# Will this change to a Trainium2 kernel pass its check?

The kernel runs 3 model parts in a row (granite350, mixerl, yuan) on the 8 cores of one Trainium2 chip. It is written with Tile and Bass and kept as a source tree under src/, which a build step joins into one file. The check builds it, runs it in the instruction-level simulator with the race detector on, and compares the outputs with a reference. The source before the change passes.

## The change

~~~diff
--- a/src/granite350/mlp.py
+++ b/src/granite350/mlp.py
@@ -103,7 +103,7 @@
 def output(S, nc, k, e):
     m, own = k.g, rows(e, True)
     k.y0_ready = []
-    for n, (line, eng) in enumerate(((S.dve, nc.vector), (S.pool, nc.gpsimd))):
+    for n, (line, eng) in enumerate((((S.dve, nc.vector), (S.pool, nc.gpsimd))[e], (S.pool, nc.gpsimd))):
         half = slice(512 * n, 512 * n + 512)
         k.y0_ready.append((line, line.settle(eng.tensor_tensor(m.y0[own, half], m.got[own, half], m.x1[own, half], op=ALU.add))))
         S.leave(line, m.y0, m.got, m.x1)
--- a/src/mixerl/channels.py
+++ b/src/mixerl/channels.py
@@ -51,12 +51,12 @@
 def first(S, nc, k):
     m, c, ar = k.m, k.consts, k.arena
     k.hT_ready = {}
-    scaled = yuan_fold.scale(S, nc, k, range(4, 8))
     for j in C.FIRST:
         came, power = factor(S, nc, k, j)
         S.pe.wait(S.dve, came)
         warm.keep(S, nc, k, 5, 10)
         turn(S, nc, k, j, norm(S, nc, k, j, power))
+    scaled = yuan_fold.scale(S, nc, k, range(4, 8))
     normed = norm(S, nc, k, 2, factor(S, nc, k, 2)[1])
     S.dve.wait(S.act, scaled)
     yuan_fold.add(S, nc, k, range(4, 8))
--- a/src/mixerl/order.py
+++ b/src/mixerl/order.py
@@ -16,14 +16,13 @@
         mlp.late_up(S, nc, k)
         S.pool.mark(nc.gpsimd.tensor_copy(k.consts.ident32[:], k.consts.ident[:]))
         S.leave(S.pool, k.consts.ident, k.consts.ident32)
-    k.stream.batch("y_in011", sent=(m.hn, g.y0))
+    k.stream.batch("y_in010", sent=(m.hn, g.y0))
     with section("mixer_tokens") as S:
         tokens.run(S, nc, k)
     for out, src in zip(m.x2full, m.x2b):
         ex.gather_rows(out, src)
     with section("granite_late_down") as S:
         mlp.late_down(S, nc, k)
-    ex.pair((g.got[mlp.rows(mlp.LATE, True), :], g.part[mlp.rows(mlp.LATE, False), :]))
     warm.waiting(k, 5, 20)
     k.stream.batch("y_in111", sent=m.x2b)
     with section("mixer_channels") as S:
@@ -32,11 +31,11 @@
         ex.scatter(m.got[j], m.part[j])
     with section("mixer_last") as S:
         channels.last(S, nc, k)
-        mlp.output(S, nc, k, mlp.LATE)
         yuan_fold.add(S, nc, k, (2, 3))
     with section("mixer_output") as S:
         output.first(S, nc, k)
     ex.send(m.y1[0][:], m.y1o[0][:], repeat="R p t f -> S p t R f")
+    ex.pair((g.got[mlp.rows(mlp.LATE, True), :], g.part[mlp.rows(mlp.LATE, False), :]))
     k.stream.batch("y_down1", sent=m.y1o[0:1])
     with section("yuan_fold") as S:
         yuan_fold.run(S, nc, k, range(8, 11))
--- a/src/setup.py
+++ b/src/setup.py
@@ -34,9 +34,8 @@
     granite_plan.loads_down(k.stream, k.w)
     yuan_plan.loads_in(k.stream, yw, ((0, 0, 0), (0, 0, 1)))
     mixer_plan.loads(k.stream, mw, "m_tok")
-    yuan_plan.loads_in(k.stream, yw, ((0, 1, 0),))
     mixer_plan.loads(k.stream, mw, "m_down")
-    yuan_plan.loads_in(k.stream, yw, ((0, 1, 1), *((1, g, h) for g in range(2) for h in range(2))))
+    yuan_plan.loads_in(k.stream, yw, ((0, 1, 0), (0, 1, 1), *((1, g, h) for g in range(2) for h in range(2))))
     yuan_plan.loads_down(k.stream, yw)
     k.beats = Beats(tc)
     k.sems = {n: tc.alloc_semaphore(f"in_{n}") for n in ("x", "cos", "sin", "gains", "late", "last", "rows", *k.rows)}
--- a/src/yuan/order.py
+++ b/src/yuan/order.py
@@ -1,3 +1,4 @@
+from src.granite350 import mlp
 from src.mixerl import channels
 from src.mixerl import output as mixer_output
 from src.yuan import config as C
@@ -9,6 +10,8 @@
         hidden.run(S, nc, k)
         for h in range(2):
             hidden.down(S, nc, k, 0, h, first=True)
+    with section("granite_late_output") as S:
+        mlp.output(S, nc, k, mlp.LATE)
     ex.gather(y.y0[:], k.g.y0[:])
     part(k, 0)
     part(k, 1)
~~~

## Review

The diff moves mlp.output for LATE from the section mixer_last into a new section of src/yuan/order.py, moves the pair exchange that fills g.got behind ex.send, and puts both halves of output on one engine line for one e. The question here is what src/granite350/mlp.py does in output, rows and late_down, and which waits stand around m.got, m.x1 and m.y0.

~~~text
$ cat -n src/granite350/mlp.py | sed -n '1,80p'
1	from src.common import transpose
2	from src.common.matmul import accumulate
3	from src.common.types import ACT, ALU, BF
4	from src.granite350 import config as C
5	EARLY, LATE = 0, 1
6	BANKS = dict(w_gate=(0, 1), w_up=(2, 3), flip=(4, 5), down=(6, 7))
7	def rows(e, own):
8	    a = 64 * (e if own else 1 - e)
9	    return slice(a, a + 64)
10	def factors(S, nc, k):
11	    small, fr = k.g.small, k.g.fr
12	    S.dve.settle(nc.vector.tensor_copy(small[:, 8:10], k.r2.broadcast_to((128, 2))))
13	    for e in (EARLY, LATE):
14	        last = nc.vector.tensor_copy(small[rows(e, False), 8 + e : 9 + e], fr[rows(e, False), :])
15	    k.factors_ready = S.dve.mark(last)
16	    S.leave(S.dve, fr, small)
17	def factor(k, e):
18	    return k.g.small[:, 8 + e : 9 + e]
19	def products(S, nc, k, e, name, ready=()):
20	    x, marks = k.g.xT[e], []
21	    for h in range(2):
22	        w = k.stream.tiles[f"{name}{h}"]
23	        if ready:
24	            S.pe.wait(S.dve, ready[h])
25	        for n in range(2):
26	            pairs = [(x[:, 4 * h + i, :], w[:, i, 512 * n : 512 * n + 512]) for i in range(4)]
27	            marks.append(accumulate(S, nc, k.arena.bank(BANKS[name][n]), pairs, first=h == 0, last=h == 1))
28	    S.leave(S.pe, x, *[k.stream.tiles[f"{name}{h}"] for h in range(2)], k.arena.pairs[BANKS[name][0] // 2])
29	    return marks[2:]
30	def gate(S, nc, k, e, marks):
31	    done = []
32	    for n in range(2):
33	        S.act.wait(S.pe, marks[n])
34	        done.append(S.act.mark(nc.scalar.activation(k.g.sg[n][:], k.arena.bank(BANKS["w_gate"][n]), ACT.Silu, scale=factor(k, e))))
35	    S.leave(S.act, k.g.small, *k.g.sg, k.arena.pairs[BANKS["w_gate"][0] // 2])
36	    return done
37	def up(S, nc, k, e, marks, gated):
38	    done = []
39	    for n in range(2):
40	        S.dve.wait(S.pe, marks[n])
41	        S.dve.wait(S.act, gated[n])
42	        bank = k.arena.bank(BANKS["w_up"][n])
43	        done.append(S.dve.mark(nc.vector.scalar_tensor_tensor(k.g.hid[n][:], bank, factor(k, e), k.g.sg[n][:], op0=ALU.mult, op1=ALU.mult)))
44	    return done
45	def flip(S, nc, k, e, n, ready, line, copy):
46	    m = k.g
47	    out = k.arena.bank(BANKS["flip"][n]).bitcast(BF)
48	    S.pe.wait(S.dve, ready)
49	    units = m.hid[n][:].rearrange("p (c i) -> p i c", i=4)
50	    t = transpose.blocks(S, nc, k.consts.ident, [out[:, 128 * i : 128 * i + 128] for i in range(4)], [units[:, i, :] for i in range(4)])
51	    line.wait(S.pe, t)
52	    return line, line.mark(copy(m.hidT[:, 2 * e + n].rearrange("p k t -> p (k t)"), out[:, 0:512]))
53	def down(S, nc, k, e, n, ready=((), ())):
54	    for f in range(2):
55	        w = k.stream.tiles[f"w_down{f}"]
56	        if ready[f]:
57	            S.pe.wait(*ready[f])
58	        pairs = [(k.g.hidT[:, 2 * e + f, i, :], w[:, i, 512 * n : 512 * n + 512]) for i in range(4)]
59	        mark = accumulate(S, nc, k.arena.bank(BANKS["down"][n]), pairs, first=f == 0, last=f == 1)
60	    return mark
61	def evacuate(S, nc, k, e, n, mark):
62	    m, half, bank = k.g, slice(512 * n, 512 * n + 512), k.arena.bank(BANKS["down"][n])
63	    own, other = rows(e, True), rows(e, False)
64	    S.act.wait(S.pe, mark)
65	    S.act.mark(nc.scalar.activation(m.part[other, half], bank[other, :], ACT.Copy, scale=C.RESIDUAL))
66	    S.dve.wait(S.pe, mark)
67	    S.dve.mark(nc.vector.scalar_tensor_tensor(m.x1[own, half], bank[own, :], C.RESIDUAL, m.x1[own, half], op0=ALU.mult, op1=ALU.add))
68	def early(S, nc, k, came, turned):
69	    m, ar = k.g, k.arena
70	    ready = [S.dve.mark(nc.vector.tensor_copy(m.xT[0][:, 4 * h : 4 * h + 4, 64:128], m.xr[0][:, 4 * h : 4 * h + 4, :])) for h in range(2)]
71	    came()
72	    factors(S, nc, k)
73	    S.act.mark(nc.scalar.copy(m.xT[1][:, :, 0:64], m.xr[1][:]))
74	    S.leave(S.act, m.xT[1], m.xr[1])
75	    marks = products(S, nc, k, EARLY, "w_gate", ready)
76	    S.act.wait(S.dve, k.factors_ready)
77	    gated = gate(S, nc, k, EARLY, marks)
78	    hid = up(S, nc, k, EARLY, products(S, nc, k, EARLY, "w_up"), gated)
79	    ready = [flip(S, nc, k, EARLY, n, hid[n], line, copy) for n, (line, copy) in enumerate(((S.act, nc.scalar.copy), (S.dve, nc.vector.tensor_copy)))]
80	    turned()
~~~

Lines 1-80 show rows and evacuate (x1 and part are written there) but not output. This reading takes the rest of src/granite350/mlp.py, from line 81 on, to learn: what do late_up, late_down and output wait for and leave, and who reads k.y0_ready within this file?

~~~text
$ cat -n src/granite350/mlp.py | sed -n '81,120p'
81	    for n in range(2):
82	        evacuate(S, nc, k, EARLY, n, down(S, nc, k, EARLY, n, ready))
83	    S.leave(S.pe, m.hidT, *m.hid, k.consts.ident, *[k.stream.tiles[f"w_down{h}"] for h in range(2)], *ar.pairs)
84	    S.leave(S.dve, m.xT[0], m.xr[0], m.x1, m.hidT, *m.hid, *m.sg, m.small, *ar.pairs)
85	    S.leave(S.act, m.part, m.hidT, m.small, *ar.pairs)
86	def late_gate(S, nc, k):
87	    gate(S, nc, k, LATE, products(S, nc, k, LATE, "w_gate"))
88	def late_up(S, nc, k):
89	    m, ar = k.g, k.arena
90	    hid = up(S, nc, k, LATE, products(S, nc, k, LATE, "w_up"), (0, 0))
91	    for n in range(2):
92	        flip(S, nc, k, LATE, n, hid[n], S.act, nc.scalar.copy)
93	    S.leave(S.pe, *m.hid, k.consts.ident, ar.pairs[2])
94	    S.leave(S.dve, *m.hid, *m.sg, m.small, ar.pairs[1])
95	    S.leave(S.act, m.hidT, ar.pairs[2])
96	def late_down(S, nc, k):
97	    m, ar = k.g, k.arena
98	    for n in range(2):
99	        evacuate(S, nc, k, LATE, n, down(S, nc, k, LATE, n))
100	    S.leave(S.pe, m.hidT, *[k.stream.tiles[f"w_down{h}"] for h in range(2)], ar.pairs[3])
101	    S.leave(S.act, m.part, ar.pairs[3])
102	    S.leave(S.dve, m.x1, ar.pairs[3])
103	def output(S, nc, k, e):
104	    m, own = k.g, rows(e, True)
105	    k.y0_ready = []
106	    for n, (line, eng) in enumerate(((S.dve, nc.vector), (S.pool, nc.gpsimd))):
107	        half = slice(512 * n, 512 * n + 512)
108	        k.y0_ready.append((line, line.settle(eng.tensor_tensor(m.y0[own, half], m.got[own, half], m.x1[own, half], op=ALU.add))))
109	        S.leave(line, m.y0, m.got, m.x1)
~~~

Lines 103-109 show that output marks each half with settle on a named engine line, stores the pair in k.y0_ready and leaves y0, got and x1. The e index means pool takes both halves for LATE. This grep over src asks who uses y0, y0_ready, y_in, y_down or g.got, and where those tiles are placed.

~~~text
$ grep -rnE 'y0|y_in|y_down|\bgot\b|mlp\.output|yw\.' src
src/common/arena.py:6:    x=2048, y0=2048, hT=2048, rope_a=4096, rope_b=4096, kr=512, v=512, qr=2048, vx=4160, kT=8192, qT=4096, p=4096,
src/results.py:12:        start(out=rows, in_=y.y0[:, c - 1, :] if c else g.y0[:])
src/setup.py:44:    buffers = [g.kall, g.vall, *g.xr, g.fr, g.got, m.xt, m.ht, *m.x2full, *m.got, *m.y1, *y.got, y.y0, *y.y2]
src/granite350/mlp.py:105:    k.y0_ready = []
src/granite350/mlp.py:108:        k.y0_ready.append((line, line.settle(eng.tensor_tensor(m.y0[own, half], m.got[own, half], m.x1[own, half], op=ALU.add))))
src/granite350/mlp.py:109:        S.leave(line, m.y0, m.got, m.x1)
src/granite350/order.py:35:        blank(S, nc, k.y.y0)
src/granite350/order.py:38:    ex.pair((g.got[mlp.rows(mlp.EARLY, True), :], g.part[mlp.rows(mlp.EARLY, False), :]))
src/granite350/plan.py:10:        y0=at("y0", "y0", [128, 1024]),
src/granite350/plan.py:33:        got=ar.place("g_got", [128, 1024], BF, RECV),
src/mixerl/output.py:8:            last = nc.tensor.matmul(out[:, 128 * j : 128 * j + 128], lhsT=c.ident[:], rhs=m.got[j][:, q, :], start=j + q == 0, stop=j + q == 8)
src/mixerl/output.py:11:    S.leave(S.pe, *m.got[0:2], c.ident, ar.pairs[bank // 2])
src/mixerl/output.py:15:    reduce.run(S, nc, c.ident, ar.bank(bank)[:, 0:128], [m.got[2][:, q, :] for q in range(8)], m.x2[:, 2, :], m.y1o[1][:])
src/mixerl/output.py:16:    S.leave(S.pe, m.got[2], c.ident, ar.pairs[bank // 2])
src/mixerl/hand.py:9:    norms.layernorm(S, nc, m.hn[0:EARLY, :], g.y0[0:EARLY, :], m.small[0:EARLY, 0:16], C.EPS, norms.half(m.small)[0:EARLY, :], k.y0_ready)
src/mixerl/hand.py:10:    S.leave(S.dve, g.y0, m.hn, m.small)
src/mixerl/order.py:11:        mlp.output(S, nc, k, mlp.EARLY)
src/mixerl/order.py:14:    ex.send(m.xt[:], g.y0[0:EARLY, :], **own)
src/mixerl/order.py:19:    k.stream.batch("y_in011", sent=(m.hn, g.y0))
src/mixerl/order.py:26:    ex.pair((g.got[mlp.rows(mlp.LATE, True), :], g.part[mlp.rows(mlp.LATE, False), :]))
src/mixerl/order.py:28:    k.stream.batch("y_in111", sent=m.x2b)
src/mixerl/order.py:32:        ex.scatter(m.got[j], m.part[j])
src/mixerl/order.py:35:        mlp.output(S, nc, k, mlp.LATE)
src/mixerl/order.py:40:    k.stream.batch("y_down1", sent=m.y1o[0:1])
src/mixerl/plan.py:25:        got=[recv(16448 + 2048 * j, f"got{j}", [128, 8, 128]) for j in range(3)],
src/yuan/output.py:6:    reduce.run(S, nc, c.ident, ar.bank(6 + i % 2)[:, 0:128], [m.got[i][:, q, :] for q in range(8)], own[:, C.UNITS[i][0], :], m.out[i][:])
src/yuan/output.py:7:    S.leave(S.pe, m.got[i], c.ident, ar.pairs[3])
src/yuan/order.py:12:    ex.gather(y.y0[:], k.g.y0[:])
src/yuan/order.py:22:    ex.scatter(m.got[2], m.part[2])
src/yuan/order.py:33:    k.ex.scatter(k.y.got[i], k.y.part[i])
src/yuan/plan.py:23:        got=[recv(28736 + 2048 * i, f"got{i}", [128, 8, 128]) for i in range(4)],
src/yuan/plan.py:24:        y0=recv(36928, "y0all", [128, 7, 1024]),
src/yuan/plan.py:30:        stream.add(f"y_in{q}{g}{h}", [128, 4, C.OWN], [(rows[:, 4 * g : 4 * g + 4, :], lambda t: t[:])])
src/yuan/plan.py:39:        stream.add(f"y_down{i}", [128, 2, C.DIM], parts, slot=slot)
src/yuan/fold.py:8:    tiles = [k.stream.tiles[f"y_in{q}{g}{h}"] for h in range(2)]
src/yuan/hidden.py:9:    w = [[k.stream.tiles[f"y_in{q}{g}0"] for g in range(2)] for q in range(2)]
src/yuan/hidden.py:49:            w = k.stream.tiles[f"y_down{b // 2}"]
src/yuan/hidden.py:57:    S.leave(S.pe, m.hid, *[k.stream.tiles[f"y_down{i}"] for i in range(3)], pair)
~~~

The grep shows y0 gathered at src/yuan/order.py:12, g_got placed in a RECV area at src/granite350/plan.py:33 and y0 at line 10. Moving the late pair and output extends the lives of part, got and x1. This asks at which offsets src/granite350/plan.py places part, x1, y0 and got, so that tiles sharing those bytes can be searched for.

~~~text
$ cat -n src/granite350/plan.py | sed -n '1,55p'
1	from types import SimpleNamespace
2	from src.common.arena import RECV
3	from src.common.types import BF, F32
4	ORDER = "(h p k) -> p h k"
5	def tensors(ar):
6	    def at(cell, name, shape, dtype=BF, at=0):
7	        return ar.cell(cell, "g_" + name, shape, dtype, at)
8	    return SimpleNamespace(
9	        x=at("x", "x", [128, 1024]),
10	        y0=at("y0", "y0", [128, 1024]),
11	        hT=at("hT", "hT", [128, 8, 128]),
12	        rope_a=at("rope_a", "rope_a", [128, 1024], F32),
13	        rope_b=at("rope_b", "rope_b", [128, 1024], F32),
14	        kr=at("kr", "kr", [128, 256]),
15	        v=at("v", "v", [128, 256]),
16	        qr=at("qr", "qr", [128, 1024]),
17	        vx=at("vx", "vx", [128, 8, 4, 65]),
18	        kT=at("kT", "kT", [128, 4, 8, 128]),
19	        kTp=ar.place("g_kTp", [128, 4, 6, 128], BF, RECV + 36928),
20	        qT=at("qT", "qT", [128, 4, 8, 4, 16]),
21	        p=[at("p", f"p{i}", [128, 512], at=1024 * i) for i in range(4)],
22	        mixT=at("mixT", "mixT", [128, 2, 4, 128]),
23	        mixN=at("mixN", "mixN", [128, 2, 4, 2, 64]),
24	        small=at("small", "small", [128, 64], F32),
25	        mrow=at("small", "mrow", [128, 16], at=256),
26	        junk0=at("mixT", "junk0", [128, 1024]),
27	        x1=at("rope_a", "x1", [128, 1024], F32),
28	        hidT=at("rope_b", "hidT", [128, 4, 4, 128]),
29	        x1b=at("qr", "x1b", [128, 1024]),
30	        xs=[at(cell, f"xs{e}", [128, 8, 64]) for e, cell in enumerate(("xo", "part"))],
31	        xr=[ar.place(f"g_xr{e}", [128, 8, 64], BF, RECV + 28736 + 1024 * e) for e in range(2)],
32	        xT=[at("hT", "xT0", [128, 8, 128]), at("qT", "xT1", [128, 8, 128], at=2048)],
33	        got=ar.place("g_got", [128, 1024], BF, RECV),
34	        fr=ar.place("g_fr", [128, 1], F32, RECV + 30784),
35	        fo=at("small2", "fo", [128, 1], F32, 448),
36	        sg=[at("p", f"sg{i}", [128, 512], F32, 2048 * i) for i in range(2)],
37	        hid=[at("mixN", f"hid{i}", [128, 512], at=1024 * i) for i in range(2)],
38	        junk=at("qT", "junk", [128, 1024]),
39	        part=at("xs", "part", [128, 1024]),
40	        kall=ar.place("g_kall", [128, 8, 256], BF, RECV),
41	        vall=ar.place("g_vall", [128, 8, 256], BF, RECV + 4096),
42	    )
43	def tile(x, t):
44	    return x.rearrange("p (h c k) -> p h k c", h=2, k=4)[:, t // 4, t % 4, :]
45	def loads(stream, w):
46	    def rows(name, h, cols=slice(0, 1024)):
47	        return w[name].rearrange("(h p k) n -> p h k n", h=2, k=4)[:, h, :, cols]
48	    def narrow(name):
49	        part = (w[name].rearrange("(h p k) n -> p h (k n)", h=2, k=4), lambda t: t[:].rearrange("p (h k) n -> p h (k n)", h=2))
50	        stream.add(name, [128, 8, 256], [part])
51	    def queries(n):
52	        parts = [(rows("w_q", h, slice(512 * n, 512 * n + 512)), lambda t, h=h: t[:, 4 * h : 4 * h + 4, :]) for h in range(2)]
53	        stream.add(f"w_q{n}", [128, 8, 512], parts)
54	    narrow("w_k")
55	    queries(0)
~~~

x1 lies in cell rope_a at 0 with 4096 bytes, part in cell xs, and got at RECV plus 0. The mixer and yuan plans are where later tiles may share these bytes. This asks what src/yuan/plan.py, whose tile y0 occurs in the diff, places over rope_a, xs, y0 and RECV plus 0.

~~~text
$ cat -n src/yuan/plan.py | sed -n '1,45p'
1	from types import SimpleNamespace
2	from src.common.arena import RECV
3	from src.common.types import BF, F32
4	from src.yuan import config as C
5	def tensors(ar):
6	    def at(cell, name, shape, dtype=BF, at=0):
7	        return ar.cell(cell, "y_" + name, shape, dtype, at)
8	    def recv(at, name, shape):
9	        return ar.place("y_" + name, shape, BF, RECV + at)
10	    return SimpleNamespace(
11	        yT=at("rope_b", "yT", [128, 8, 256]),
12	        rt=at("qr", "rt", [128, 2, 128], F32),
13	        rb=at("qr", "rb", [128, 256], F32, 1024),
14	        junk=[at("xs", "junk0", [128, 1024]), at("xo", "junk1", [128, 1024])],
15	        hid=at("rope_a", "hid", [128, 6, 256]),
16	        tg=[at("mixT", f"tg{i}", [128, 256], F32, 1024 * i) for i in range(2)],
17	        tu=[at("mixN", f"tu{i}", [128, 256], F32, 1024 * i) for i in range(2)],
18	        sg=[at("x", f"sg{i}", [128, 256], F32, 1024 * i) for i in range(2)],
19	        part=[at("kT", f"part{i}", [128, 1024], at=2048 * i) for i in range(4)],
20	        out=[at("vx", f"out{i}", [128, 128], at=3072 + 256 * i) for i in range(4)],
21	        small=at("small", "small", [128, 8], F32),
22	        diag=[at(cell, f"diag{i}", [128, 2, 128], at=a + 512 * (i % 4)) for i in range(5) for cell, a in [(("kT", 6144), ("qr", 0))[i // 4]]],
23	        got=[recv(28736 + 2048 * i, f"got{i}", [128, 8, 128]) for i in range(4)],
24	        y0=recv(36928, "y0all", [128, 7, 1024]),
25	        y2=[recv(2048 * i, f"y2all{i}", [128, 8, 128]) for i in range(4)],
26	    )
27	def loads_in(stream, w, tiles):
28	    for q, g, h in tiles:
29	        rows = w[("w_gate", "w_up")[q]].rearrange("(h p i) n -> h p i n", h=2, i=8)[h]
30	        stream.add(f"y_in{q}{g}{h}", [128, 4, C.OWN], [(rows[:, 4 * g : 4 * g + 4, :], lambda t: t[:])])
31	def loads_down(stream, w):
32	    for i, slot in ((0, 11), (2, 12), (1, 10)):
33	        parts = []
34	        for q in range(2):
35	            a, n = C.HID[2 * i + q]
36	            parts.append((w["w_down"][a : a + n, :], lambda t, q=q, n=n: t[0:n, q, :]))
37	            if n < 128:
38	                parts.append((w["w_down"][0 : 128 - n, :], lambda t, q=q, n=n: t[n:128, q, :]))
39	        stream.add(f"y_down{i}", [128, 2, C.DIM], parts, slot=slot)
~~~

No result stands between the reading of src/yuan/plan.py and this one. The new section of the diff follows hidden.run and hidden.down. This asks which tiles src/yuan/hidden.py writes and reads, on which engines, and what it leaves, so that a write over the bytes of x1, part or got ahead of output can be found.

~~~text
$ cat -n src/yuan/hidden.py | sed -n '1,70p'
1	from src.common.matmul import accumulate
2	from src.common.types import ACT, ALU
3	from src.yuan import config as C
4	from src.yuan import norm
5	RING = (0, 1, 3)
6	def run(S, nc, k):
7	    m, ar = k.y, k.arena
8	    k.hid_done, marks = [], {}
9	    w = [[k.stream.tiles[f"y_in{q}{g}0"] for g in range(2)] for q in range(2)]
10	    def product(b, q):
11	        a, n = C.HID[b]
12	        if b >= 3:
13	            S.pe.wait(S.dve, k.hid_done[b - 3])
14	        out = ar.bank(2 * RING[b % 3] + q)[0:n, 0:256]
15	        for g in range(2):
16	            S.pe.wait(*k.yT_ready[g])
17	            marks[b, q] = accumulate(S, nc, out, [(w[q][g][:, i, a : a + n], m.yT[:, 4 * g + i, :]) for i in range(4)], first=g == 0, last=g == 1)
18	    pad_units(S, nc, k)
19	    S.dve.wait(S.pool, S.pool.n)
20	    for b in range(3):
21	        product(b, 0)
22	    norm.factors(S, nc, k)
23	    for b in range(3):
24	        product(b, 1)
25	    S.dve.wait(S.act, k.rb_ready)
26	    for b, (a, n) in enumerate(C.HID):
27	        gate, up = (ar.bank(2 * RING[b % 3] + q)[0:n, 0:256] for q in range(2))
28	        tg, tu, sg = (x[b % 2][0:n, :] for x in (m.tg, m.tu, m.sg))
29	        S.dve.wait(S.pe, marks[b, 0])
30	        S.act.wait(S.dve, S.dve.mark(nc.vector.tensor_tensor(tg, gate, m.rb[0:n, :], op=ALU.mult)))
31	        s = S.act.mark(nc.scalar.activation(sg, tg, ACT.Silu))
32	        S.dve.wait(S.pe, marks[b, 1])
33	        S.dve.settle(nc.vector.tensor_tensor(tu, up, m.rb[0:n, :], op=ALU.mult))
34	        S.dve.wait(S.act, s)
35	        k.hid_done.append(S.dve.mark(nc.vector.tensor_tensor(m.hid[0:n, b, :], tu, sg, op=ALU.mult)))
36	        if b + 3 < len(C.HID):
37	            for q in range(2):
38	                product(b + 3, q)
39	    pairs = [ar.pairs[i] for i in RING]
40	    S.leave(S.pe, m.yT, *w[0], *w[1], *pairs)
41	    S.leave(S.act, *m.sg, *m.tg)
42	    S.leave(S.dve, m.rb, m.hid, *m.tg, *m.tu, *m.sg, *pairs)
43	def down(S, nc, k, t, h, first=False):
44	    m, ar = k.y, k.arena
45	    last = len(C.HID) - 1
46	    for n, q in enumerate((2 * h, 2 * h + 1)):
47	        bank = ar.bank(4 * (1 - t) + q)
48	        for b in range(last + 1):
49	            w = k.stream.tiles[f"y_down{b // 2}"]
50	            if first:
51	                S.pe.wait(S.dve, k.hid_done[b])
52	            inst = nc.tensor.matmul(bank, lhsT=m.hid[:, b, 128 * t : 128 * t + 128], rhs=w[:, b % 2, 512 * q : 512 * q + 512], start=b == 0, stop=b == last)
53	        line, copy = ((S.act, nc.scalar.copy), (S.dve, nc.vector.tensor_copy))[n]
54	        line.wait(S.pe, S.pe.mark(inst))
55	        line.mark(copy(m.part[2 * t + h][:, 512 * n : 512 * n + 512], bank))
56	    pair = ar.pairs[2 * (1 - t) + h]
57	    S.leave(S.pe, m.hid, *[k.stream.tiles[f"y_down{i}"] for i in range(3)], pair)
58	    S.leave(S.act, m.part[2 * t + h], pair)
59	    S.leave(S.dve, m.part[2 * t + h], pair)
60	def pad_units(S, nc, k):
61	    _zeros(S, nc, k.y.hid[:, 5, :])
62	    S.leave(S.pool, k.y.hid)
63	def _zeros(S, nc, rows):
64	    S.pool.wait(S.pool, S.pool.n)
65	    for a, b in ((32, 64), (64, 128)):
66	        S.pool.settle(nc.gpsimd.memset(rows[a:b], 0.0))
~~~

src/yuan/plan.py:15 puts hid [128, 6, 256] in cell rope_a, where granite x1 starts (granite plan line 27), and hidden.run writes hid at lines 35 and 61 ahead of the moved output; line 14 puts junk0 in xs with part. The question is whether src/common/arena.py makes overlapping tiles wait for release, rename bytes, or check nothing.

~~~text
$ cat -n src/common/arena.py | sed -n '1,60p'
1	from src.common.types import F32, U8
2	SLOT, SLOTS = 8192, 13
3	RING, CONST, RECV, WORK = 0, 106496, 110592, 163328
4	END = 212832
5	CELLS = dict(
6	    x=2048, y0=2048, hT=2048, rope_a=4096, rope_b=4096, kr=512, v=512, qr=2048, vx=4160, kT=8192, qT=4096, p=4096,
7	    mixT=2048, mixN=2048, small=512, small2=512, xs=2080, xo=2080, part=2048,
8	)
9	class Arena:
10	    def __init__(self, nc, stack):
11	        self.nc = nc
12	        self.base = -(-nc.sbuf_base // 32) * 32
13	        stack.enter_context(nc.sbuf_tensor("arena", [128, END], U8))
14	        at, self.cells = WORK, {}
15	        for name, size in CELLS.items():
16	            self.cells[name] = (at, at + size)
17	            at += size
18	        assert at <= END, at
19	        self.pairs = [nc.alloc_psum_tensor(f"pair{i}", [128, 1024], F32) for i in range(4)]
20	    def place(self, name, shape, dtype, offset):
21	        return self.nc.alloc_sbuf_tensor_at(name, list(shape), dtype, offset=self.base + offset)
22	    def cell(self, cell, name, shape, dtype, at=0, wide=False):
23	        a, b = self.cells[cell]
24	        size = 4 if dtype == F32 else 2
25	        for d in shape[1:]:
26	            size *= d
27	        assert wide or a + at + size <= b, (name, at, size)
28	        return self.place(name, shape, dtype, a + at)
29	    def bank(self, i):
30	        return self.pairs[i // 2][:, 512 * (i % 2) : 512 * (i % 2) + 512]
31	class Region:
32	    def __init__(self, arena, start, end):
33	        self.arena, self.at, self.end = arena, start, end
34	    def __call__(self, name, shape, dtype, size):
35	        n = size
36	        for d in shape[1:]:
37	            n *= d
38	        t = self.arena.place(name, shape, dtype, self.at)
39	        self.at += -(-n // 32) * 32
40	        assert self.at <= self.end, (name, self.at, self.end)
41	        return t
~~~

No result stands between the arena reading and this grep. The order of accesses to shared bytes also depends on how leave, settle and wait are implemented and on how sends, pair and batch release their tiles. This grep over src asks in which files and lines those functions and the stream are defined.

~~~text
$ grep -rnE 'def (leave|settle|mark|wait|section|pair|batch|send|gather|add|cell|place|enter|release|scatter)\b|^class |overlap|release' src
src/common/section.py:1:class Line:
src/common/section.py:4:    def mark(self, inst):
src/common/section.py:8:    def settle(self, inst):
src/common/section.py:11:    def wait(self, line, n):
src/common/section.py:15:class Section:
src/common/section.py:29:    def leave(self, line, *tensors):
src/common/section.py:32:class Beats:
src/common/section.py:36:    def section(self, name):
src/common/arena.py:9:class Arena:
src/common/arena.py:20:    def place(self, name, shape, dtype, offset):
src/common/arena.py:22:    def cell(self, cell, name, shape, dtype, at=0, wide=False):
src/common/arena.py:31:class Region:
src/common/stream.py:4:class Stream:
src/common/stream.py:9:    def add(self, name, shape, parts, slot=None):
src/common/stream.py:11:    def batch(self, *items, sent=()):
src/common/stream.py:23:    def place(self, name):
src/common/consts.py:3:class Consts:
src/common/exchange.py:4:class Exchange:
src/common/exchange.py:8:    def send(self, out, src, **pattern):
src/common/exchange.py:16:    def scatter(self, out, src):
src/common/exchange.py:18:    def pair(self, *transfers):
src/common/exchange.py:26:    def gather(self, out, src):
src/granite350/query.py:5:class State:
src/build.py:43:class Module:
src/build.py:181:    def place(name):
src/yuan/fold.py:16:def add(S, nc, k, units):
src/yuan/fold.py:25:def section(k, units, line):
~~~

src/common/arena.py:20-28 places each tensor at its fixed offset with no release wait, so hid and x1 share rope_a bytes 0 to 3071, since 6 times 256 times 2 is 3072. This asks what src/common/section.py makes of leave, mark and section: do they only order accesses, in which order, and on which tensors?

~~~text
$ cat -n src/common/section.py | sed -n '1,60p'
1	class Line:
2	    def __init__(self, eng, sem):
3	        self.eng, self.sem, self.n, self.met = eng, sem, 0, {}
4	    def mark(self, inst):
5	        inst.then_inc(self.sem, 1)
6	        self.n += 1
7	        return self.n
8	    def settle(self, inst):
9	        self.wait(self, self.mark(inst))
10	        return self.n
11	    def wait(self, line, n):
12	        if n > self.met.get(line, 0):
13	            self.eng.wait_ge(line.sem, n)
14	            self.met[line] = n
15	class Section:
16	    def __init__(self, tc, sems, name):
17	        self.tc, self.name, self.done = tc, name, {}
18	        nc = tc.nc
19	        self.pe, self.act, self.dve, self.pool = (Line(e, s) for e, s in zip((nc.tensor, nc.scalar, nc.vector, nc.gpsimd), sems))
20	    def __enter__(self):
21	        self.body = self.tc.tile_critical(name=self.name, done=self.done)
22	        self.body.__enter__()
23	        return self
24	    def __exit__(self, *exc):
25	        for line in (self.pe, self.act, self.dve, self.pool):
26	            if line.n:
27	                self.done.setdefault((line.sem, line.n), [])
28	        return self.body.__exit__(*exc)
29	    def leave(self, line, *tensors):
30	        if line.n:
31	            self.done.setdefault((line.sem, line.n), []).extend(t[:] for t in tensors)
32	class Beats:
33	    def __init__(self, tc):
34	        self.tc, self.k = tc, 0
35	        self.sets = [[tc.alloc_semaphore(f"{e}{i}") for e in ("pe", "act", "dve", "pool")] for i in range(2)]
36	    def section(self, name):
37	        self.k += 1
38	        return Section(self.tc, self.sets[self.k % 2], name)
~~~

No result stands between the section reading and this one. The order around the inserted section lies in src/yuan/order.py, which the diff patches. This asks whether hidden.run is issued before the new section in one unconditional flow, and what is issued after it that reads y0 or writes got.

~~~text
$ cat -n src/yuan/order.py | sed -n '1,40p'
1	from src.mixerl import channels
2	from src.mixerl import output as mixer_output
3	from src.yuan import config as C
4	from src.yuan import hidden, norm, output
5	def run(k):
6	    nc, m, y, ex, section = k.nc, k.m, k.y, k.ex, k.beats.section
7	    with section("yuan_hidden") as S:
8	        norm.turn(S, nc, k)
9	        hidden.run(S, nc, k)
10	        for h in range(2):
11	            hidden.down(S, nc, k, 0, h, first=True)
12	    ex.gather(y.y0[:], k.g.y0[:])
13	    part(k, 0)
14	    part(k, 1)
15	    product(k, 2)
16	    out(k, 0)
17	    product(k, 3)
18	    out(k, 1)
19	    out(k, 2)
20	    with section("mixer_down2") as S:
21	        channels.down(S, nc, k, 2)
22	    ex.scatter(m.got[2], m.part[2])
23	    out(k, 3)
24	    with section("mixer_output2") as S:
25	        mixer_output.last(S, nc, k, bank=0)
26	    ex.gather_rows(m.y1[1], m.y1o[1])
27	def product(k, i):
28	    t, h = C.UNITS[i]
29	    with k.beats.section(f"yuan_down{h}") as S:
30	        hidden.down(S, k.nc, k, t, h)
31	    part(k, i)
32	def part(k, i):
33	    k.ex.scatter(k.y.got[i], k.y.part[i])
34	def out(k, i):
35	    with k.beats.section(f"yuan_output{i}") as S:
36	        output.run(S, k.nc, k, i)
37	    k.ex.gather_rows(k.y.y2[i], k.y.out[i])
~~~

No result stands between the previous readings and this one. The diff changes the load order and names y_in010 in batch. This asks how src/common/stream.py assigns slots and issues loads in batch: does a batch take the next loads up to the named one, and can the new order and names cause a missing tile or a cycle?

~~~text
$ cat -n src/common/stream.py | sed -n '1,60p'
1	from src.common.arena import SLOT, SLOTS
2	from src.common.types import BF
3	RINGS = 16
4	class Stream:
5	    def __init__(self, arena, tc):
6	        self.tc, self.nc, self.arena, self.n, self.batches = tc, tc.nc, arena, 0, 0
7	        self.sems = [tc.alloc_semaphore(f"ring{i}") for i in range(RINGS)]
8	        self.plan, self.tiles = [], {}
9	    def add(self, name, shape, parts, slot=None):
10	        self.plan.append((name, shape, parts, len(self.plan) % SLOTS if slot is None else slot))
11	    def batch(self, *items, sent=()):
12	        self.batches += 1
13	        done = {}
14	        with self.tc.tile_critical(name=f"stream{self.batches}", done=done):
15	            if sent:
16	                self.nc.sync.clobber_nop([self.nc.sync.lower_ap(b[:]) for b in sent])
17	            for item in items:
18	                for eng, tile, sem, copies in self._upto(item) if isinstance(item, str) else [item]:
19	                    for out, src in copies:
20	                        eng.dma_start(out=out, in_=src).then_inc(sem, 16)
21	                    done.setdefault((sem, 16 * len(copies)), []).extend([tile[:], *(b[:] for b in sent)])
22	                    sent = ()
23	    def place(self, name):
24	        _, shape, parts, slot = next(each for each in self.plan if each[0] == name)
25	        if name not in self.tiles:
26	            self.tiles[name] = self.arena.place(name, shape, BF, SLOT * slot)
27	        return self.tiles[name]
28	    def _upto(self, last):
29	        name = None
30	        while name != last:
31	            name, shape, parts, slot = self.plan[self.n]
32	            tile = self.place(name)
33	            yield self.nc.sync, tile, self.sems[self.n % RINGS], [(part(tile), src) for src, part in parts]
34	            self.n += 1
~~~

No result stands between the previous readings and this one. If hid overwrites x1, the result depends on whether the simulator reports a read of bytes that now belong to another tensor or silently computes wrong values. This grep over lib/concourse asks where the simulator tracks the owner or the last writer of SBUF bytes.

~~~text
$ grep -rnE 'alloc_sbuf_tensor_at|uninit|stale|unwritten|another tensor|overwritten' lib/concourse
(library or docs, not printed)
~~~

The lib/concourse grep did not show whether the simulator tracks the owner of SBUF bytes; src/yuan/order.py:7-12 shows hidden.run ahead of the insertion point, and src/common/section.py:29-31 only records releases. For hid, 3072 bytes against 4096 of x1 from the same start settles the overlap. The part, got and load timing hazards stay partly open. The question is how the check reports the overlap.

## Verdict

1. The change moves mlp.output(LATE) from mixer_last to behind yuan_hidden, moves the pair that fills g.got, and delays y_in011 and scale.
2. x1 fills rope_a (granite plan:27, 4096 bytes). Yuan hid starts there (yuan plan:15): 6 × 256 × 2 = 3072 bytes. arena.py:20-28 places both at fixed offsets without renaming.
3. Before, output read x1 in mixer_last, ahead of these writes. Now hidden.py:35 (vector) and :61-66 (gpsimd) write hid first, and the new section then reads rows 64-127 of x1 (mlp.py:7-9, 108). Both 2048-byte halves are hit. section.py:29-31 only records orders and saves no value. This hazard fires.
4. part and yuan junk0 share xs (granite plan:39, yuan plan:14). The writer of junk0 was not read: open. The receive bytes of got at RECV against the mixer's tiles: open.
5. Batch y_in010 ends one plan entry short of the old end; slots follow plan position (stream.py:10, 28-34), so it needs no additional slot. The later y_in011 against scale was not followed to fold.py: open.
6. The gpsimd line for both halves keeps settle and leave, and hand.py:9 uses the EARLY list: likely harmless.
7. The x1 read weighs most. It is likely ordered behind hid, so no race; its first 3072 bytes now belong to hid. Bad read is likely, wrong values the alternative if ownership is not checked.

Forecast: bad read.

## The check

~~~text
tile_stack_granite350_mixerl_yuan.py: 42 modules, 1472 lines
E   concourse.bass_interp.WorkerFailure: Worker process crashed during simulation: 1 (exit code 1), 2 (exit code 1), 3 (exit code 1), 4 (exit code 1), 5 (exit code 1), 6 (exit code 1), 7 (exit code 1), 8 (exit code 1)
E   Worker 1 raised RuntimeError: Attempt to read data for sbuf tensor timed_kernel/g_x1_115 (id: 28) accessed memory that's potentially conflicting with
E     - timed_kernel/y_hid_169 (debug: Some(OpDebugInfo(OpDebugInfoData { op_name: None, tensorizer_id: None, filename: Some("tile_stack_granite350_mixerl_yuan.py"), lineno: Some(55), bass_funcname: Some("common_arena__Arena.place"), kernel_name: Some("test_tile_stack_granite350_mixerl_yuan:timed_kernel"), 
E    [len(self.mem_ids) = 153]
E   caused by RuntimeError: in instruction I-2685: OpDebugInfo(OpDebugInfoData { op_name: None, tensorizer_id: None, filename: Some("tile_stack_granite350_mixerl_yuan.py"), lineno: Some(917), bass_funcname: Some("granite350_mlp__output"), kernel_name: Some("test_tile_stack_granite350_mixerl_yuan:timed_kernel"), 
E   (The other workers' errors are in this exception's `raised`, and on stderr.)
1 failed
~~~

## Finding the cause

The check names g_x1 read in output while y_hid last wrote its bytes, so the overlap in rope_a is confirmed. One possible cure is another cell for hid, one not live during yuan_hidden. Which cells, p and qT among them, does src/mixerl/plan.py, printed by the first grep with got, give to mixer tiles?

~~~text
$ cat -n src/mixerl/plan.py | sed -n '1,45p'
1	from types import SimpleNamespace
2	from src.common.arena import RECV
3	from src.common.types import BF, F32
4	def tensors(ar):
5	    def at(cell, name, shape, dtype=BF, at=0, wide=False):
6	        return ar.cell(cell, "m_" + name, shape, dtype, at, wide)
7	    def recv(at, name, shape):
8	        return ar.place("m_" + name, shape, BF, RECV + at)
9	    return SimpleNamespace(
10	        hn=at("x", "hn", [128, 1024]),
11	        hj=[at("kT", f"hj{i}", [128, 1024], at=2048 * i) for i in range(3)],
12	        hT=at("qT", "hT", [128, 8, 384], wide=True),
13	        gc=at("vx", "gc", [128, 4, 384]),
14	        x2b=[at(cell, f"x2b{j}", [128, 140], at=a) for j, (cell, a) in enumerate((("xo", 1056), ("part", 1536), ("hT", 0)))],
15	        part=[at("rope_b", "part0", [128, 8, 128]), at("rope_b", "part1", [128, 8, 128], at=2048), at("hT", "part2", [128, 8, 128])],
16	        gt=at("mixT", "gt", [128, 4, 128]),
17	        h=at("mixT", "h", [128, 3, 128], at=1024),
18	        x2=at("part", "x2", [128, 3, 128], F32),
19	        y1o=[at("kr", "y1o0", [128, 2, 128]), at("v", "y1o1", [128, 128])],
20	        small=at("small2", "small", [128, 64], F32),
21	        b_up=at("small2", "b_up", [128, 4], F32, 256),
22	        xt=recv(8192, "xt", [128, 3, 128]),
23	        ht=recv(8960, "ht", [128, 3, 128]),
24	        x2full=[recv(9728 + 2240 * j, f"x2full{j}", [128, 8, 140]) for j in range(3)],
25	        got=[recv(16448 + 2048 * j, f"got{j}", [128, 8, 128]) for j in range(3)],
26	        y1=[recv(22592, "y1a", [128, 2, 8, 128]), recv(26688, "y1b", [128, 8, 128])],
27	    )
28	def loads(stream, w, *names):
29	    tok = [
30	        (w["w_tu0"].rearrange("(k p) n -> p k n", p=128), lambda t: t[:, 0:1536].rearrange("p (k n) -> p k n", k=3)),
31	        (w["w_td0"].rearrange("(k p) n -> p k n", p=128), lambda t: t[:, 1536:3072].rearrange("p (k n) -> p k n", k=4)),
32	    ]
33	    every = {
34	        "m_tok": ([128, 3072], tok),
35	        "m_up": ([128, 8, 512], [(w["w_c0up"].rearrange("(p k) n -> p k n", p=128), lambda t: t[:])]),
36	        "m_down": ([128, 4, 1024], [(w["w_c0down"].rearrange("(k p) n -> p k n", p=128), lambda t: t[:])]),
37	    }
38	    for name in names:
39	        stream.add(name, *every[name])
~~~

Mixer hT takes 8 times 384 times 2, or 6144, bytes from qT: the whole of qT (4096) and 2048 bytes of p; the yuan plan's printed lines put nothing in qT. The open junk0 hazard over part also matters. Which lines in src use hT, junk and the p and qT cells?

~~~text
$ grep -rnE 'hT\b|\.junk\b|"qT"|"p"|"xs"' src
src/common/arena.py:6:    x=2048, y0=2048, hT=2048, rope_a=4096, rope_b=4096, kr=512, v=512, qr=2048, vx=4160, kT=8192, qT=4096, p=4096,
src/granite350/query.py:16:        S.dve.wait(S.pe, accumulate(S, nc, ar.bank(3 + kv)[:, 0:256], [(m.hT[:, i, :], w_q[:, i, cols]) for i in range(8)]))
src/granite350/query.py:21:    S.dve.wait(S.pe, accumulate(S, nc, ar.bank(5)[:, 0:256], [(m.hT[:, i, :], w_v[:, i, :]) for i in range(8)]))
src/granite350/query.py:25:    S.leave(S.pe, m.hT, m.qr, c.ident, c.zeros, *ar.pairs, w_q, w_v)
src/granite350/query.py:26:    S.leave(S.dve, m.hT, m.rope_a, m.rope_b, m.qr, m.qT, m.small, k.cos, k.sin, *ar.pairs)
src/granite350/query.py:36:    return accumulate(S, nc, k.arena.bank(bank), [(k.g.hT[:, i, :], wq[:, i, :]) for i in range(8)])
src/granite350/front.py:53:        flipped.append(S.dve.mark(nc.vector.tensor_tensor(m.hT[:, 4 * h : 4 * h + 4, :], src, gain, op=ALU.mult)))
src/granite350/front.py:58:        done = accumulate(S, nc, ar.bank(2)[:, 0:256], [(m.hT[:, i, :], w[:, i, :]) for i in range(4 * h, 4 * h + 4)], first=h == 0, last=h == 1)
src/granite350/mixout.py:42:    norms.square_sum(S, nc, m.junk[:], m.x1b[:], k.ss2)
src/granite350/mixout.py:47:    S.leave(S.act, *m.xs, *m.xT, m.x1b, m.junk, m.small, m.mixT, ar.pairs[1])
src/granite350/plan.py:11:        hT=at("hT", "hT", [128, 8, 128]),
src/granite350/plan.py:20:        qT=at("qT", "qT", [128, 4, 8, 4, 16]),
src/granite350/plan.py:21:        p=[at("p", f"p{i}", [128, 512], at=1024 * i) for i in range(4)],
src/granite350/plan.py:32:        xT=[at("hT", "xT0", [128, 8, 128]), at("qT", "xT1", [128, 8, 128], at=2048)],
src/granite350/plan.py:36:        sg=[at("p", f"sg{i}", [128, 512], F32, 2048 * i) for i in range(2)],
src/granite350/plan.py:38:        junk=at("qT", "junk", [128, 1024]),
src/granite350/plan.py:39:        part=at("xs", "part", [128, 1024]),
src/granite350/attention.py:27:    S.leave(S.pe, m.hT, k.stream.tiles["w_q1"], m.kall, m.kT, m.kTp, m.qT, m.mrow, m.vx, m.qr, m.mixN, c.ident, c.zeros, *m.p)
src/mixerl/plan.py:12:        hT=at("qT", "hT", [128, 8, 384], wide=True),
src/mixerl/plan.py:14:        x2b=[at(cell, f"x2b{j}", [128, 140], at=a) for j, (cell, a) in enumerate((("xo", 1056), ("part", 1536), ("hT", 0)))],
src/mixerl/plan.py:15:        part=[at("rope_b", "part0", [128, 8, 128]), at("rope_b", "part1", [128, 8, 128], at=2048), at("hT", "part2", [128, 8, 128])],
src/mixerl/channels.py:24:    k.hT_ready[j] = (line, line.mark(copy(m.hT[:, :, 128 * j : 128 * j + 128], out.rearrange("p (i t) -> p i t", i=8))))
src/mixerl/channels.py:34:        t = accumulate(S, nc, out, [(w[:, i, 128 * n : 128 * n + 128], m.hT[:, i, cols]) for i in range(8)])
src/mixerl/channels.py:70:    S.leave(S.pe, m.hT, c.ident, c.zeros, k.stream.tiles["m_up"], *ar.pairs[0:2], *m.hj)
src/mixerl/channels.py:71:    S.leave(S.act, m.hT, m.gc, m.b_up, *ar.pairs[0:2])
src/mixerl/channels.py:72:    S.leave(S.dve, *m.x2full, m.hT, m.small, *ar.pairs[0:2], *m.hj)
src/mixerl/channels.py:80:    S.leave(S.pe, m.hT, m.gc, k.stream.tiles["m_up"], *ar.pairs[0:2])
src/yuan/norm.py:16:    rows = [(m.junk[t][:].rearrange("p (c f) -> p c f", c=8), y1[:, t], m.small[:, t : t + 1]) for t in range(2)]
src/yuan/norm.py:33:    S.leave(S.act, k.m.y1[0], m.yT, m.junk[0], m.small, m.rb, ar.pairs[2])
src/yuan/norm.py:34:    S.leave(S.dve, k.m.y1[0], m.junk[1], m.yT, m.rt, m.small, ar.pairs[2])
src/yuan/plan.py:14:        junk=[at("xs", "junk0", [128, 1024]), at("xo", "junk1", [128, 1024])],
~~~

The listing shows mixer hT read at src/mixerl/channels.py:34 and left at lines 70-72 and 80, and junk0 used by src/yuan/norm.py:16 on y1, which is sent before the moved pair. Does the reading of hT end in last, which runs in mixer_last, or does down at a later point also read it?

~~~text
$ cat -n src/mixerl/channels.py | sed -n '20,99p'
20	    cols = m.hj[j][:].rearrange("p (q i) -> p i q", i=8)
21	    t = transpose.blocks(S, nc, c.ident, [out[:, 128 * i : 128 * i + 128] for i in range(8)], [cols[:, i, :] for i in range(8)])
22	    line, copy = ((S.act, nc.scalar.copy), (S.dve, nc.vector.tensor_copy))[j > 0]
23	    line.wait(S.pe, t)
24	    k.hT_ready[j] = (line, line.mark(copy(m.hT[:, :, 128 * j : 128 * j + 128], out.rearrange("p (i t) -> p i t", i=8))))
25	def up(S, nc, k, group):
26	    m, ar = k.m, k.arena
27	    w = k.stream.tiles["m_up"]
28	    for j in group:
29	        S.pe.wait(*k.hT_ready[j])
30	    cols = slice(128 * group[0], 128 * group[-1] + 128)
31	    k.gelu_done = []
32	    for n in range(4):
33	        out = ar.bank(n)[:, 0 : 128 * len(group)]
34	        t = accumulate(S, nc, out, [(w[:, i, 128 * n : 128 * n + 128], m.hT[:, i, cols]) for i in range(8)])
35	        S.act.wait(S.pe, t)
36	        k.gelu_done.append(S.act.mark(nc.scalar.activation(m.gc[:, n, cols], out, ACT.Gelu_apprx_tanh, bias=m.b_up[:, n : n + 1])))
37	def down(S, nc, k, j):
38	    m, ar = k.m, k.arena
39	    w = k.stream.tiles["m_down"]
40	    for mark in k.gelu_done:
41	        S.pe.wait(S.act, mark)
42	    for n in range(2):
43	        out = ar.bank(4 + 2 * (j % 2) + n)
44	        t = accumulate(S, nc, out, [(m.gc[:, q, 128 * j : 128 * j + 128], w[:, q, 512 * n : 512 * n + 512]) for q in range(4)])
45	        line, copy = ((S.act, nc.scalar.copy), (S.dve, nc.vector.tensor_copy))[n]
46	        line.wait(S.pe, t)
47	        line.mark(copy(m.part[j][:, 4 * n : 4 * n + 4, :], out.rearrange("p (c f) -> p c f", c=4)))
48	    S.leave(S.pe, m.gc, w, ar.pairs[2 + j % 2])
49	    S.leave(S.act, m.part[j], ar.pairs[2 + j % 2])
50	    S.leave(S.dve, m.part[j], ar.pairs[2 + j % 2])
51	def first(S, nc, k):
52	    m, c, ar = k.m, k.consts, k.arena
53	    k.hT_ready = {}
54	    for j in C.FIRST:
55	        came, power = factor(S, nc, k, j)
56	        S.pe.wait(S.dve, came)
57	        warm.keep(S, nc, k, 5, 10)
58	        turn(S, nc, k, j, norm(S, nc, k, j, power))
59	    scaled = yuan_fold.scale(S, nc, k, range(4, 8))
60	    normed = norm(S, nc, k, 2, factor(S, nc, k, 2)[1])
61	    S.dve.wait(S.act, scaled)
62	    yuan_fold.add(S, nc, k, range(4, 8))
63	    up(S, nc, k, C.FIRST)
64	    S.pe.wait(S.act, k.gelu_done[0])
65	    turn(S, nc, k, 2, normed)
66	    yuan_fold.scale(S, nc, k, (2, 3))
67	    for j in C.FIRST:
68	        down(S, nc, k, j)
69	    k.gelu_done = []
70	    S.leave(S.pe, m.hT, c.ident, c.zeros, k.stream.tiles["m_up"], *ar.pairs[0:2], *m.hj)
71	    S.leave(S.act, m.hT, m.gc, m.b_up, *ar.pairs[0:2])
72	    S.leave(S.dve, *m.x2full, m.hT, m.small, *ar.pairs[0:2], *m.hj)
73	    S.leave(S.pool, m.small)
74	def last(S, nc, k):
75	    m, ar = k.m, k.arena
76	    k.hT_ready = {j: (S.act, 0) for j in C.LAST}
77	    up(S, nc, k, C.LAST)
78	    k.gelu_done = []
79	    nc.scalar.preload_act_table(ACT.Silu)
80	    S.leave(S.pe, m.hT, m.gc, k.stream.tiles["m_up"], *ar.pairs[0:2])
81	    S.leave(S.act, m.gc, m.b_up, *ar.pairs[0:2])
~~~

Lines 74-81 show that up in last is the end of the hT readings, and line 44 shows that down takes gc. Cell qT then looks free for hid from mixer_last on, if nothing else is placed there by raw offset. Who uses Region, wide, WORK or direct place calls in src?

~~~text
$ grep -rnE 'Region\(|wide=|WORK|\.place\(|RECV \+|CONST\b' src
src/common/arena.py:3:RING, CONST, RECV, WORK = 0, 106496, 110592, 163328
src/common/arena.py:14:        at, self.cells = WORK, {}
src/common/arena.py:22:    def cell(self, cell, name, shape, dtype, at=0, wide=False):
src/common/arena.py:28:        return self.place(name, shape, dtype, a + at)
src/common/arena.py:38:        t = self.arena.place(name, shape, dtype, self.at)
src/common/stream.py:26:            self.tiles[name] = self.arena.place(name, shape, BF, SLOT * slot)
src/common/stream.py:32:            tile = self.place(name)
src/setup.py:2:from src.common.arena import CONST, RECV, Arena, Region
src/setup.py:20:    region = Region(ar, CONST, RECV)
src/granite350/plan.py:19:        kTp=ar.place("g_kTp", [128, 4, 6, 128], BF, RECV + 36928),
src/granite350/plan.py:31:        xr=[ar.place(f"g_xr{e}", [128, 8, 64], BF, RECV + 28736 + 1024 * e) for e in range(2)],
src/granite350/plan.py:33:        got=ar.place("g_got", [128, 1024], BF, RECV),
src/granite350/plan.py:34:        fr=ar.place("g_fr", [128, 1], F32, RECV + 30784),
src/granite350/plan.py:40:        kall=ar.place("g_kall", [128, 8, 256], BF, RECV),
src/granite350/plan.py:41:        vall=ar.place("g_vall", [128, 8, 256], BF, RECV + 4096),
src/mixerl/plan.py:5:    def at(cell, name, shape, dtype=BF, at=0, wide=False):
src/mixerl/plan.py:8:        return ar.place("m_" + name, shape, BF, RECV + at)
src/mixerl/plan.py:12:        hT=at("qT", "hT", [128, 8, 384], wide=True),
src/yuan/plan.py:9:        return ar.place("y_" + name, shape, BF, RECV + at)
~~~

The grep shows no direct placing over the qT cell beyond the plans already printed: direct place calls lie in the receive area, the ring or the constants. One order stays open: part must be sent before junk0 in the same cell xs is written. Where does src/mixerl/order.py put the moved pair, relative to the yuan norm that pairs junk0 with y1?

~~~text
$ cat -n src/mixerl/order.py | sed -n '1,50p'
1	from src.common import warm
2	from src.granite350 import mlp
3	from src.granite350.config import EARLY
4	from src.mixerl import channels, hand, output, tokens
5	from src.mixerl import config as C
6	from src.yuan import fold as yuan_fold
7	def run(k):
8	    nc, g, m, ex, section = k.nc, k.g, k.m, k.ex, k.beats.section
9	    own = dict(rearrange="R (j i) (S f) -> S (i R) j f", sizes={"i": 16})
10	    with section("mixer_hand") as S:
11	        mlp.output(S, nc, k, mlp.EARLY)
12	        hand.run(S, nc, k)
13	    ex.send(m.ht[:], m.hn[0:EARLY, :], **own)
14	    ex.send(m.xt[:], g.y0[0:EARLY, :], **own)
15	    with section("granite_late_up") as S:
16	        mlp.late_up(S, nc, k)
17	        S.pool.mark(nc.gpsimd.tensor_copy(k.consts.ident32[:], k.consts.ident[:]))
18	        S.leave(S.pool, k.consts.ident, k.consts.ident32)
19	    k.stream.batch("y_in010", sent=(m.hn, g.y0))
20	    with section("mixer_tokens") as S:
21	        tokens.run(S, nc, k)
22	    for out, src in zip(m.x2full, m.x2b):
23	        ex.gather_rows(out, src)
24	    with section("granite_late_down") as S:
25	        mlp.late_down(S, nc, k)
26	    warm.waiting(k, 5, 20)
27	    k.stream.batch("y_in111", sent=m.x2b)
28	    with section("mixer_channels") as S:
29	        channels.first(S, nc, k)
30	    for j in C.FIRST:
31	        ex.scatter(m.got[j], m.part[j])
32	    with section("mixer_last") as S:
33	        channels.last(S, nc, k)
34	        yuan_fold.add(S, nc, k, (2, 3))
35	    with section("mixer_output") as S:
36	        output.first(S, nc, k)
37	    ex.send(m.y1[0][:], m.y1o[0][:], repeat="R p t f -> S p t R f")
38	    ex.pair((g.got[mlp.rows(mlp.LATE, True), :], g.part[mlp.rows(mlp.LATE, False), :]))
39	    k.stream.batch("y_down1", sent=m.y1o[0:1])
40	    with section("yuan_fold") as S:
41	        yuan_fold.run(S, nc, k, range(8, 11))
42	        yuan_fold.on_pe(S, nc, k, range(11, 16))
~~~

Lines 37-42 send part right behind y1 and ahead of the later yuan sections, while src/yuan/norm.py:16 pairs junk with y1, so the junk0 writes likely come after the pair. The moved output needs the arrival in got. How do pair and gather in src/common/exchange.py (lines 18 and 26 by the earlier grep) order the arrivals for later readers?

~~~text
$ cat -n src/common/exchange.py | sed -n '1,45p'
1	from concourse import mybir
2	from concourse.replica_groups import get_cc_xor_peer_info
3	from src.common.types import ALL, I32
4	class Exchange:
5	    def __init__(self, tc, stack, buffers, count):
6	        self.tc, self.k = tc, 0
7	        self.cc = stack.enter_context(tc.collective(replica_groups=ALL, shared_outs=[b[:] for b in buffers], sems=count))
8	    def send(self, out, src, **pattern):
9	        sem = self._next()
10	        inc = self.cc.remote_dma_broadcast_einops(out, src, remote_sem=sem, **pattern)
11	        self.cc.wait_inc(sem, inc, acquire=[out])
12	    def gather_rows(self, out, src):
13	        src = src[:].bitcast(I32)
14	        out, src = (_flat(t, n) for t, n in ((out[:].bitcast(I32), 2), (src, 1)))
15	        self.send(out, src, repeat="R p f -> S p R f")
16	    def scatter(self, out, src):
17	        self.send(out[:], _flat(src[:], 1), rearrange="R p (S f) -> S p R f")
18	    def pair(self, *transfers):
19	        transfers = [(self._next(), *(_flat(t, 1) for t in each)) for each in transfers]
20	        for arm in self.tc.SwitchCoreId([mybir.EngineType.Pool], n=128):
21	            peer = get_cc_xor_peer_info(arm.logical % 128, 1)
22	            for sem, out, src in transfers:
23	                self.cc.remote_dma(out.bitcast(I32), src.bitcast(I32), remote_sem=sem, pid=peer.peer_pid, routing_id=peer.peer_routing_id, dma_engine_mask=peer.peer_dma_mask)
24	        for sem, out, src in transfers:
25	            self.cc.wait_inc(sem, bin(peer.peer_dma_mask).count("1"), acquire=[out])
26	    def gather(self, out, src):
27	        sem = self._next()
28	        for arm in self.tc.SwitchCoreId([mybir.EngineType.Pool], n=128):
29	            core = arm.logical % 128
30	            rank = core % 8
31	            if rank:
32	                peer = get_cc_xor_peer_info(core, rank)
33	                self.cc.remote_dma(out[:, rank - 1, :], src, remote_sem=sem, pid=peer.peer_pid, routing_id=peer.peer_routing_id, dma_engine_mask=peer.peer_dma_mask)
34	            else:
35	                masks = [get_cc_xor_peer_info(core + r, r).peer_dma_mask for r in range(1, 8)]
36	                self.cc.wait_inc(sem, sum(bin(m).count("1") for m in masks), acquire=[out])
37	    def _next(self):
38	        self.k += 1
39	        return self.cc.sems[self.k - 1]
40	def _flat(ap, dims):
41	    names = "abcd"[: len(ap.shape) - 1]
42	    kept, merged = names[: dims - 1], names[dims - 1 :]
43	    return ap.rearrange(f"p {' '.join(names)} -> p {' '.join(kept)} ({' '.join(merged)})") if len(merged) > 1 else ap
~~~

pair at lines 18-25 of src/common/exchange.py names out as acquired, so later readers of got wait for the arrival. The y_in011 tile now loads only with the batch of mixer/order line 27. Which places call the yuan fold, and could a call before that line read units of y_in011?

~~~text
$ grep -rnE 'yuan_fold|fold\.|def (scale|run|on_pe|add|turn|factors)\b|UNIT|stream\.batch' src
src/schedule.py:6:def run(tc, ins, outs):
src/common/reduce.py:2:def run(S, nc, ident, bank, parts, residual, out):
src/common/stream.py:9:    def add(self, name, shape, parts, slot=None):
src/results.py:1:from src.yuan.config import UNITS
src/results.py:13:    for i, (t, h) in enumerate(UNITS):
src/granite350/query.py:10:def run(S, nc, k):
src/granite350/query.py:43:def turn(S, nc, k, kv, bank, ready):
src/granite350/mlp.py:10:def factors(S, nc, k):
src/granite350/order.py:5:def run(k):
src/granite350/order.py:13:    k.stream.batch(gains[0], x, "w_k", cos, sin, "w_v")
src/granite350/order.py:22:    k.stream.batch("w_q1", sent=(g.kr,))
src/granite350/order.py:23:    k.stream.batch("w_o1", *gains[1:], rows, *own, "w_down1", sent=(g.v,))
src/granite350/order.py:31:    k.stream.batch("m_down", sent=(*g.xs, g.fo))
src/granite350/order.py:33:        mixer_fold.scale(S, nc, k)
src/granite350/order.py:37:        mlp.early(S, nc, k, came, lambda: fold.run(S, nc, k, (0, 1)))
src/granite350/order.py:41:        fold.diagonals(S, nc, k, range(11, 16))
src/granite350/front.py:32:def run(S, nc, k):
src/granite350/mixout.py:6:def run(S, nc, k):
src/granite350/mixout.py:35:            fold.products(S, nc, k, 2)
src/granite350/mixout.py:40:    fold.bias(S, nc, k, 2)
src/granite350/mixout.py:50:def factors(S, nc, k):
src/granite350/attention.py:4:def run(S, nc, k):
src/granite350/attention.py:34:def turn(S, nc, k):
src/granite350/keys.py:3:def turn(S, nc, k, kp, bank):
src/mixerl/tokens.py:2:def run(S, nc, k):
src/mixerl/hand.py:5:def run(S, nc, k):
src/mixerl/order.py:6:from src.yuan import fold as yuan_fold
src/mixerl/order.py:7:def run(k):
src/mixerl/order.py:19:    k.stream.batch("y_in010", sent=(m.hn, g.y0))
src/mixerl/order.py:27:    k.stream.batch("y_in111", sent=m.x2b)
src/mixerl/order.py:34:        yuan_fold.add(S, nc, k, (2, 3))
src/mixerl/order.py:39:    k.stream.batch("y_down1", sent=m.y1o[0:1])
src/mixerl/order.py:40:    with section("yuan_fold") as S:
src/mixerl/order.py:41:        yuan_fold.run(S, nc, k, range(8, 11))
src/mixerl/order.py:42:        yuan_fold.on_pe(S, nc, k, range(11, 16))
src/mixerl/channels.py:5:from src.yuan import fold as yuan_fold
src/mixerl/channels.py:16:def turn(S, nc, k, j, normed):
src/mixerl/channels.py:59:    scaled = yuan_fold.scale(S, nc, k, range(4, 8))
src/mixerl/channels.py:62:    yuan_fold.add(S, nc, k, range(4, 8))
src/mixerl/channels.py:66:    yuan_fold.scale(S, nc, k, (2, 3))
(53 lines in all)
~~~

The grep shows the calls that scale and add units 4 to 7 at src/mixerl/channels.py:59 and 62, after the batch that loads y_in011, so no lost load shows there. The printed plans leave cell qT without a tile after mixer_last. Does the check pass once hid lies in qT?

The message says that instruction I-2685 in output reads g_x1 while its bytes were last written through y_hid. x1 fills cell rope_a, 4096 bytes (src/granite350/plan.py:27), and hid, 3072 bytes, starts at the same place (src/yuan/plan.py:15). hidden.run writes hid (src/yuan/hidden.py:35 and 61) in section yuan_hidden. The change took mlp.output(LATE) out of mixer_last, ahead of those writes, and put it behind that section in src/yuan/order.py, so the sum takes hid bytes for x1. The inserted output section set it off. Cell qT, 4096 bytes, is free by then: mixer hT, its last user in the printed plans, is read in channels.up and ends in mixer_last (src/mixerl/channels.py:74-81). Moving hid there keeps the late output.

~~~diff
--- a/src/yuan/plan.py
+++ b/src/yuan/plan.py
@@ -12,7 +12,7 @@
         rt=at("qr", "rt", [128, 2, 128], F32),
         rb=at("qr", "rb", [128, 256], F32, 1024),
         junk=[at("xs", "junk0", [128, 1024]), at("xo", "junk1", [128, 1024])],
-        hid=at("rope_a", "hid", [128, 6, 256]),
+        hid=at("qT", "hid", [128, 6, 256]),
         tg=[at("mixT", f"tg{i}", [128, 256], F32, 1024 * i) for i in range(2)],
         tu=[at("mixN", f"tu{i}", [128, 256], F32, 1024 * i) for i in range(2)],
         sg=[at("x", f"sg{i}", [128, 256], F32, 1024 * i) for i in range(2)],
~~~

The read of x1 likely finds its own bytes, and the kernel likely passes with the late output still behind yuan_hidden. If another fault remains, it likely concerns part and junk0 in cell xs, whose writer was not read, or the extra section's semaphores.

~~~text
tile_stack_granite350_mixerl_yuan.py: 42 modules, 1472 lines
Relative error of output 0 in the simulator: 1.542e-03
Relative error of output 1 in the simulator: 3.785e-03
Relative error of output 2 in the simulator: 4.881e-03
1 passed
~~~

## Why

In src/granite350/plan.py x1 fills cell rope_a, 4096 bytes, and in src/yuan/plan.py hid, 3072 bytes, started at the same place. The change moved mlp.output for LATE from mixer_last to a section behind yuan_hidden. In yuan_hidden, hidden.run and pad_units write hid, so output then read x1 from bytes last written through y_hid. The failing run names g_x1, y_hid and granite350_mlp__output. The passing run changed one line, moving hid to cell qT, and kept the late output and the rest of the change; this isolates the shared bytes as the cause of that failure.

To carry away: in these versions, the LATE sum in output held where its read of x1 came before hid was written or hid lay in another cell, and failed where hid was written over x1 first.

Read before the verdict: src/granite350/mlp.py:1-80, src/granite350/mlp.py:81-120, src/granite350/plan.py:1-55, src/yuan/plan.py:1-45, src/yuan/hidden.py:1-70, src/common/arena.py:1-60, src/common/section.py:1-60, src/yuan/order.py:1-40, src/common/stream.py:1-60.
